# Will this change to a Trainium2 kernel pass its check?

The kernel runs 3 model parts in a row (mamba780, stable3, mt5d) on the 8 cores of one Trainium2 chip. It is written with Tile and Bass and kept as a source tree under src/, which a build step joins into one file. The check builds it, runs it in the instruction-level simulator with the race detector on, and compares the outputs with a reference. The source before the change passes.

## The change

~~~diff
--- a/src/common/stream.py
+++ b/src/common/stream.py
@@ -4,7 +4,7 @@
         self.tc, self.nc = tc, tc.nc
         self.ring = [tc.alloc_semaphore(f"load{i}") for i in range(DEPTH)]
         self.counts, self.issued, self.done = [0] * DEPTH, 0, None
-        self.gentle = False
+        self.flight = DEPTH
     def enter(self, done):
         self.counts, self.done = [0] * DEPTH, done
     def load(self, tensor, out, source):
@@ -12,8 +12,8 @@
         sem = self.ring[slot]
         if self.counts[slot]:
             self.nc.sync.wait_ge(sem, self.counts[slot])
-        before = (self.issued - 1) % DEPTH
-        if self.gentle and self.counts[before]:
+        before = (self.issued - self.flight) % DEPTH
+        if self.flight < DEPTH and self.counts[before]:
             self.nc.sync.wait_ge(self.ring[before], self.counts[before])
         self.nc.sync.dma_start(out=out, in_=source).then_inc(sem, 16)
         self.issued += 1
--- a/src/schedule.py
+++ b/src/schedule.py
@@ -30,10 +30,11 @@
         m_load.weights(g, m, ins, at, at.pid)
         s_load.cache(g, s.k, ins["stable3_k_past"], range(1))
         g.stream.vectors("s_vectors", nc.sync, s_load.vectors(s, ins))
-        s_load.cache(g, s.k, ins["stable3_k_past"], range(1, 7))
+        s_load.cache(g, s.k, ins["stable3_k_past"], range(1, 12))
         switch(g, LOG_EXP)
         at.ready = consts.build(g)
         at.cleared = links.clear(g, m)
+        queries.clear(g, s)
         masks.masks(g, s, at)
         conv.diagonals(g, m, at, range(3, 5), at.early, 7)
         m_norm.norm(g, m, at)
@@ -53,13 +54,13 @@
         switch(g, LOG_EXP)
     x.deal(m.every[:].bitcast(INT32), m.mine[:].bitcast(INT32), "R p S c -> S p R c")
     with g.section("turn a"):
-        turns.turn("ADADADADA")
+        turns.turn("ADADADADADADAD")
     with g.section("mamba out"):
         finish.finish(g, m, at)
     x.gather(m.y0[:], m.y[:], "R p c -> S p R c")
     nc.gpsimd.dma_start(out=by_core(outs[0][:, :]), in_=m.y0[:])
     with g.section("turn b"):
-        turns.turn("DADADADA")
+        turns.turn("ADADADA")
 def stable(g, m, s, t, at, x, ins, outs, turns):
     nc = g.nc
     with g.section("attention"):
@@ -67,46 +68,46 @@
         s_norm.stats(g, s, at, m.y0)
         nc.sync.wait_ge(g.dve.sem, at.arrived)
         weights = s_load.projections(g, s, ins)
-        turns.tickets = dict(enumerate(s_load.cache(g, s.k, ins["stable3_k_past"], range(7, 12)), 7))
+        turns.turn("DA")
         s_norm.norm(g, s, at, m.y0)
-        project.project(g, s, at, range(0, 5), weights)
+        turns.turn("ADA")
+        project.project(g, s, at, range(0, 1), weights)
+        turns.turn("DA")
+        project.project(g, s, at, range(1, 2), weights)
+        turns.turn("DA")
+        project.project(g, s, at, range(2, 5), weights)
         v_loads = s_load.cache(g, s.v, ins["stable3_v_past"], range(8))
         nc.sync.wait_ge(*own)
         nc.sync.wait_ge(g.pe.sem, at.h_read)
         v_loads += s_load.cache(g, s.v, ins["stable3_v_past"], range(8, 11))
         s_load.head_weights(g, s, ins, at.pid)
         v_loads += s_load.cache(g, s.v, ins["stable3_v_past"], range(11, 12))
-        g.stream.gentle = True
+        values.clear(g, s, at)
+        project.turn(g, s, at, 0)
+        queries.queries(g, s, at)
+        scores.scores(g, s, at, turns, 0)
+        scored = [at.scored]
+        project.turn(g, s, at, 1)
+        project.product(g, s, at)
+        softmax.new_scores(g, s, at)
+        scores.rows(g, s, at, 0, scored[0])
+        scores.scores(g, s, at, turns, 1)
+        scored.append(at.scored)
+        scores.scores(g, s, at, turns, 2)
+        softmax.powers(g, s, at, 0)
+        scores.rows(g, s, at, 1, scored[1])
+        softmax.weights(g, s, at, 0)
+        softmax.powers(g, s, at, 1)
+        scores.rows(g, s, at, 2, at.scored)
+        softmax.weights(g, s, at, 1)
+        softmax.powers(g, s, at, 2)
+        softmax.weights(g, s, at, 2)
+        nc.sync.wait_ge(g.pe.sem, at.scored)
+        g.stream.flight = 3
+        t_load.rows(g, ins, "mem", t.mem)
         for names, tiles in ((("w_q", "w_k", "w_v"), (t.wq, t.wk, t.wv)), (("w_ck", "w_cv", "w_cq"), (t.wck, t.wcv, t.wcq))):
             t_load.heads(g, ins, at.pid, names, tiles)
         s_load.rest_weights(g, s, ins, at.pid)
-        values.clear(g, s, at)
-        project.turn(g, s, at, 0)
-        queries.queries(g, s, at)
-        project.turn(g, s, at, 1)
-        project.product(g, s, at)
-        softmax.new_scores(g, s, at)
-        scores.scores(g, s, at, turns, 0)
-        first = at.scored
-        turns.turn("A")
-        scores.rows(g, s, at, 0, first)
-        softmax.powers(g, s, at, 0)
-        turns.turn("DA")
-        scores.scores(g, s, at, turns, 1)
-        second = at.scored
-        softmax.weights(g, s, at, 0)
-        turns.turn("A")
-        scores.rows(g, s, at, 1, second)
-        softmax.powers(g, s, at, 1)
-        turns.turn("AADA")
-        softmax.weights(g, s, at, 1)
-        turns.turn("DADAD")
-        scores.scores(g, s, at, turns, 2)
-        scores.rows(g, s, at, 2, at.scored)
-        softmax.powers(g, s, at, 2)
-        softmax.weights(g, s, at, 2)
-        nc.sync.wait_ge(g.pe.sem, at.scored)
-        t_load.rows(g, ins, "mem", t.mem)
         t_load.out_weights(g, ins, "w_o", t.wo)
         t_load.out_weights(g, ins, "w_co", t.wco)
         for name, tile in (("w_gate", t.wg), ("w_up", t.wu), ("w_down", t.wd)):
@@ -175,7 +176,7 @@
     x.gather(t.last[:], t.y[:], "R p c -> S p R c")
     nc.sync.dma_start(out=by_core(outs[2][:, :]), in_=t.last[:])
 def run(g, m, s, t, x, ins, outs):
-    at = SimpleNamespace(pb={}, st={}, diag={}, powers={})
+    at = SimpleNamespace(pb={}, st={}, diag={}, powers={}, qb={})
     m.g_o = g.vectors.add(ins["mamba780_g_o"])
     t.gains = [g.vectors.add(ins["mt5d_" + name]) for name in ("g_a", "g_c", "g_m")]
     turns = keys.Keys(g, s)
--- a/src/stable3/config.py
+++ b/src/stable3/config.py
@@ -17,6 +17,7 @@
 THIRDS, IN_THIRD = 3, 16
 SPAN = 32 * LOW
 HIDE = -1e30
+PAD = 112
 IN_TILE = 8
 IN_LOAD = 4
 TURNS = IN_TILE * ROW // 1024
--- a/src/stable3/masks.py
+++ b/src/stable3/masks.py
@@ -13,10 +13,7 @@
         one = p.by_head[:, a, :]
         dve.up(nc.vector.tensor_reduce(one, ident.rearrange("p (q a i l) -> p a l q i", q=2, a=2, l=2)[:, a], Axis.XY, Alu.add))
     side = dve.up(nc.vector.tensor_reduce(p.by_side[:], ident.rearrange("p (x l) -> p l x", l=2), Axis.X, Alu.add))
-    filled = pool.up(nc.gpsimd.memset(p.shift[:], 1.0))
-    nc.gpsimd.wait_ge(pool.sem, filled)
-    pool.up(nc.gpsimd.affine_select(p.shift[:], p.shift[:], [[1, 320]], Alu.is_equal, 0.0, base=-128, channel_multiplier=-1))
     pool.up(nc.gpsimd.memset(p.weights[:, :2], -2.0 / c.D))
     pool.up(nc.gpsimd.memset(p.weights[:, 2:], -1.0 / c.D))
-    g.finished(p.by_seq, p.third, p.by_pair, p.by_head, p.by_side, p.shift, p.weights, k.ident32)
+    g.finished(p.by_seq, p.third, p.by_pair, p.by_head, p.by_side, p.weights, k.ident32)
 
--- a/src/stable3/plan.py
+++ b/src/stable3/plan.py
@@ -17,9 +17,8 @@
             ("gb", [128, 2, c.KT], BF16), ("gain", [128, 2, c.KT], F32), ("turn", [c.B, 2, 2 * c.ROT], BF16),
             ("sums", [128, 3], F32), ("weights", [128, 3], F32), ("mean", [128, 1], F32), ("sq", [128, 2], F32), ("var", [128, 1], F32),
             ("log", [128, 1], F32), ("rstd", [128, 1], F32),
-            ("ht", [128, c.KT, c.B], BF16), ("qk", [c.B, 2, c.OWN], BF16), ("straight", [c.B, 2, c.HEADS, 2 * c.ROT], F32), ("swap", [c.B, 2, c.HEADS, 2, c.ROT], F32),
+            ("ht", [128, c.KT, c.B], BF16), ("q", [c.B, c.HEADS, 2 * c.PAD + c.HEAD], BF16), ("k_new", [c.B, c.HEADS, c.HEAD], BF16), ("straight", [c.B, 2, c.HEADS, 2 * c.ROT], F32), ("swap", [c.B, 2, c.HEADS, 2, c.ROT], F32),
             ("v_new", [c.B, c.OWN], BF16), ("s_new", [c.B, c.HEADS], F32),
-            ("qt", [c.HEAD, c.B, c.HEADS], BF16), ("shift", [c.HEAD, 320], BF16),
             ("new", [128, c.THIRDS], F32), ("top", [128, c.THIRDS], F32), ("shift_by", [128, c.THIRDS], F32), ("total", [128, c.THIRDS], F32),
             ("p_new", [128, c.THIRDS], F32), ("inverse", [128, c.THIRDS], F32),
             ("by_seq", [c.B, 2, 16], F32),
@@ -32,7 +31,7 @@
             take(r.rest, name, shape, dtype)
         work = r.third.again()
         for name, shape, dtype in (
-            ("product", [c.B, c.HEADS, c.HEAD], F32), ("s_spread", [c.B, 2, 2, 16, 2], F32), ("qb", [128, 12, c.PAIRS, 2 * c.HEADS], BF16),
+            ("product", [c.B, c.HEADS, c.HEAD], F32), ("s_spread", [c.B, 2, 2, 16, 2], F32), ("qb", [128, 12, c.HEADS, c.B], BF16),
             ("mask", [128, c.LOW, 2, 16], F32), ("st", [128, c.THIRDS, c.SPAN], F32), ("e", [128, c.THIRDS, c.SPAN], BF16), ("p", [128, c.THIRDS, c.SPAN], BF16),
             ("pb", [128, c.THIRDS, c.LOW, c.IN_THIRD, 2 * c.HEADS], BF16), ("p_spread", [128, c.THIRDS, 32], F32),
             ("new_diag", [c.B, c.HEADS, c.B], BF16), ("mix", [c.HEAD, c.HEADS, c.B], BF16),
--- a/src/stable3/project.py
+++ b/src/stable3/project.py
@@ -19,7 +19,7 @@
 def turn(g, p, at, i):
     nc, pe, act, dve = g.nc, g.pe, g.act, g.dve
     ps = g.arena.bank(2 + i)[:c.B, :c.OWN].rearrange("p (h e) -> p h e", h=c.HEADS)
-    out = p.qk[:, i].rearrange("p (h e) -> p h e", h=c.HEADS)
+    out = p.k_new[:] if i else p.q[:, :, c.PAD:c.PAD + c.HEAD]
     nc.vector.wait_ge(pe.sem, at.qkv)
     nc.vector.wait_ge(g.pool.sem, at.sin)
     shape = [c.B, c.HEADS, 2 * c.ROT]
@@ -30,13 +30,13 @@
     plain = dve.up(nc.vector.tensor_copy(out[:, :, 2 * c.ROT:], ps[:, :, 2 * c.ROT:]))
     nc.vector.wait_ge(dve.sem, crossed)
     at.turned = dve.up(nc.vector.tensor_tensor(out[:, :, :2 * c.ROT], p.straight[:, i], p.swap[:, i].rearrange("p h s r -> p h (s r)"), Alu.add))
-    g.finished(p.qk, p.turn, p.straight, p.swap, g.arena.pairs[1])
+    g.finished(p.k_new if i else p.q, p.turn, p.straight, p.swap, g.arena.pairs[1])
 def product(g, p, at):
     nc, pe, act, dve = g.nc, g.pe, g.act, g.dve
     nc.scalar.wait_ge(pe.sem, at.qkv)
     act.up(nc.scalar.copy(p.v_new[:], g.arena.bank(4)[:c.B, :c.OWN]))
     nc.vector.wait_ge(dve.sem, at.turned)
-    both = dve.up(nc.vector.tensor_tensor(p.product[:].rearrange("p h e -> p (h e)"), p.qk[:, 0], p.qk[:, 1], Alu.mult))
+    both = dve.up(nc.vector.tensor_tensor(p.product[:], p.q[:, :, c.PAD:c.PAD + c.HEAD], p.k_new[:], Alu.mult))
     nc.vector.wait_ge(dve.sem, both)
     summed = dve.up(nc.vector.tensor_reduce(p.s_new[:], p.product[:], Axis.X, Alu.add))
     nc.vector.wait_ge(dve.sem, summed)
@@ -44,5 +44,5 @@
     new = p.s_new[:].rearrange("p (a l) -> p a l", a=2).unsqueeze(2).to_broadcast(shape)
     for q in range(2):
         at.s_spread = dve.up(nc.vector.tensor_tensor(p.s_spread[:, q], p.by_seq[:, q].unsqueeze(1).unsqueeze(3).to_broadcast(shape), new, Alu.mult))
-    g.finished(p.v_new, p.qk, p.product, p.s_new, p.s_spread, p.by_seq, g.arena.pairs[2])
+    g.finished(p.v_new, p.q, p.k_new, p.product, p.s_new, p.s_spread, p.by_seq, g.arena.pairs[2])
 
--- a/src/stable3/queries.py
+++ b/src/stable3/queries.py
@@ -1,25 +1,26 @@
 from src.common.arena import BF16
 from src.stable3 import config as c
+ENGINES = "DADDAD"
+def clear(g, p):
+    g.pool.up(g.nc.gpsimd.memset(p.q[:], 0.0))
+    g.finished(p.q)
 def queries(g, p, at):
     nc, k, pe, act, dve = g.nc, g.consts, g.pe, g.act, g.dve
-    ps = g.arena.bank(5, BF16)[:c.HEAD, :c.HEADS * c.B]
+    shifts = [d for _, cut in c.CUTS for d in cut]
+    free = {}
     nc.tensor.wait_ge(dve.sem, at.turned)
-    for h in range(c.HEADS):
-        last = nc.tensor.transpose(ps[:, c.B * h:c.B * h + c.B], p.qk[:, 0, c.HEAD * h:c.HEAD * h + c.HEAD], k.ident[:c.B, :c.B])
-    done = pe.up(last)
-    nc.vector.wait_ge(pe.sem, done)
-    qt = dve.up(nc.vector.tensor_copy(p.qt[:], ps.rearrange("p (h b) -> p b h", h=c.HEADS)))
-    nc.tensor.wait_ge(dve.sem, qt)
-    free = [None, None]
-    for i, d in enumerate(d for _, cut in c.CUTS for d in cut):
-        side = i % 2
-        out = g.arena.bank(side)[:, :c.HEADS * c.B]
-        if free[side]:
-            nc.tensor.wait_ge(*free[side])
-        done = pe.up(nc.tensor.matmul(out, p.shift[:, 128 + d:256 + d], p.qt[:].rearrange("p b h -> p (b h)"), start=True, stop=True))
-        count, engine, copy = (act, nc.scalar, nc.scalar.copy) if side else (dve, nc.vector, nc.vector.tensor_copy)
+    for i, letter in enumerate(ENGINES):
+        bank = (0, 1, 5)[i % 3]
+        ps = g.arena.bank(bank, BF16)[:, :2 * c.HEADS * c.B]
+        if bank in free:
+            nc.tensor.wait_ge(*free[bank])
+        for j, d in enumerate(shifts[2 * i:2 * i + 2]):
+            for h in range(c.HEADS):
+                first = c.B * (c.HEADS * j + h)
+                last = nc.tensor.transpose(ps[:, first:first + c.B], p.q[:, h, c.PAD + d:c.PAD + d + 128], k.ident[:c.B, :c.B])
+        done = pe.up(last)
+        count, engine, copy = (act, nc.scalar, nc.scalar.copy) if letter == "A" else (dve, nc.vector, nc.vector.tensor_copy)
         engine.wait_ge(pe.sem, done)
-        free[side] = count.sem, count.up(copy(p.qb[:, i].rearrange("p m x -> p (m x)"), out))
-    at.qb = free
-    g.finished(p.qk, p.qt, p.shift, p.qb, k.ident, g.arena.pairs[0], g.arena.pairs[2])
+        free[bank] = at.qb[letter] = count.sem, count.up(copy(p.qb[:, 2 * i:2 * i + 2].rearrange("p i h b -> p (i h b)"), ps))
+    g.finished(p.q, p.qb, k.ident, g.arena.pairs[0], g.arena.pairs[2])
 
--- a/src/stable3/scores.py
+++ b/src/stable3/scores.py
@@ -2,7 +2,7 @@
 def scores(g, p, at, keys, n):
     nc, pe, dve = g.nc, g.pe, g.dve
     banks = g.arena.pairs[(1, 0, 1)[n]]
-    for ready in [*at.qb, *keys.turned.values()]:
+    for ready in [*at.qb.values(), *keys.turned.values()]:
         nc.tensor.wait_ge(*ready)
     if n == 1:
         nc.tensor.wait_ge(g.act.sem, at.new)
@@ -13,7 +13,7 @@
         tile, done = p.k[pair // c.IN_TILE], 0
         for j, (first, shifts) in enumerate(c.CUTS):
             count, chunk, col = len(shifts), 128 * (5 * (pair % c.IN_TILE) + j), 64 * i + 8 * first
-            last = nc.tensor.matmul(banks[:, col:col + 8 * count], tile[:, chunk:chunk + 128], p.qb[:, done:done + count, pair, :],
+            last = nc.tensor.matmul(banks[:, col:col + 8 * count], tile[:, chunk:chunk + 128], p.qb[:, done:done + count, :, 2 * pair:2 * pair + 2],
                                     start=(i % 8, j) == (0, 0), stop=(i % 8, j) == (7, 4), skip_group_check=True)
             done += count
     at.scored = pe.up(last)
@@ -24,7 +24,7 @@
     nc.vector.wait_ge(pe.sem, scored)
     for quarter in range(4):
         quad = slice(32 * quarter, 32 * quarter + 32)
-        src = banks[quad, :].rearrange("p (i s x l) -> p x s i l", s=c.LOW, x=4, l=2)[:, quarter]
+        src = banks[quad, :].rearrange("p (i s a l q) -> p q a s i l", s=c.LOW, a=2, l=2, q=2)[:, quarter // 2, quarter % 2]
         at.st[n] = dve.up(nc.vector.transpose(p.st[quad, n, :], src))
     g.finished(p.st, banks)
 
--- a/src/stable3/softmax.py
+++ b/src/stable3/softmax.py
@@ -6,7 +6,7 @@
     at.mask = dve.up(nc.vector.tensor_scalar(p.mask[:], p.by_side[:].unsqueeze(1).unsqueeze(3).to_broadcast([128, c.LOW, 2, 16]), -c.HIDE, c.HIDE, Alu.mult, Alu.add))
     ps = g.arena.bank(0)[:, :c.THIRDS]
     nc.tensor.wait_ge(dve.sem, at.s_spread)
-    nc.tensor.wait_ge(*at.qb[0])
+    nc.tensor.wait_ge(*at.qb["D"])
     done = pe.up(nc.tensor.matmul(ps, p.s_spread[:].rearrange("p q a i l -> p (q a i l)"), p.third[:], start=True, stop=True))
     nc.scalar.wait_ge(pe.sem, done)
     at.new = act.up(nc.scalar.copy(p.new[:], ps))
~~~

## Review

The change moves key turns, key loads, the query build and the third-phase loads. What order do the sections and the stable function of src/schedule.py have before the change, and which waits stand between the load groups?

~~~text
$ cat -n src/schedule.py | sed -n '1,80p'
1	from types import SimpleNamespace
2	from concourse import mybir
3	import concourse.bass as bass
4	from src.common import consts
5	from src.common.clock import warm
6	from src.common.tables import EXP_TANH, LOG_EXP, switch
7	from src.mamba780 import conv, decay, finish, gate, links, mix
8	from src.mamba780 import load as m_load
9	from src.mamba780 import norm as m_norm
10	from src.mt5d import add_out, cross_attention, forward, own_attention, prepare, source
11	from src.mt5d import load as t_load
12	from src.mt5d import norm as t_norm
13	from src.stable3 import config as sc
14	from src.stable3 import keys, masks, out, project, queries, scores, softmax, values
15	from src.stable3 import load as s_load
16	from src.stable3 import norm as s_norm
17	Engine = mybir.EngineType
18	ORDERED = {Engine.PE, Engine.Activation, Engine.DVE, Engine.Pool}
19	INT32 = mybir.dt.int32
20	def by_core(columns):
21	    return columns.rearrange("t (r c) -> t r c", r=8)
22	def mamba(g, m, s, t, at, x, ins, outs, turns):
23	    nc = g.nc
24	    with g.section("mamba in"):
25	        at.x = g.stream.vectors("m_x", nc.scalar, [(m.x, m.x[:], ins["mamba780_x"][:, :])])
26	        at.early = g.stream.vectors("m_early", nc.scalar, m_load.early(m, ins))
27	        at.rows = g.stream.vectors("rows", nc.scalar, g.vectors.loads)
28	        at.pid = nc.sync.partition_id()
29	        at.late = g.stream.vectors("m_late", nc.sync, m_load.late(m, ins, at.pid))
30	        m_load.weights(g, m, ins, at, at.pid)
31	        s_load.cache(g, s.k, ins["stable3_k_past"], range(1))
32	        g.stream.vectors("s_vectors", nc.sync, s_load.vectors(s, ins))
33	        s_load.cache(g, s.k, ins["stable3_k_past"], range(1, 7))
34	        switch(g, LOG_EXP)
35	        at.ready = consts.build(g)
36	        at.cleared = links.clear(g, m)
37	        masks.masks(g, s, at)
38	        conv.diagonals(g, m, at, range(3, 5), at.early, 7)
39	        m_norm.norm(g, m, at)
40	        decay.steps(g, m, at)
41	        switch(g, EXP_TANH)
42	        conv.diagonals(g, m, at, range(0, 3), at.late, 6)
43	        at.pair = conv.conv(g, m, at, m.w_pair, at.w_pair, (3, 2), (4, 5))
44	        decay.fade(g, m, at)
45	        at.vectors = g.vectors.turn(g, at.rows, 7)
46	        gate.gate(g, m, at)
47	        links.links(g, m, at)
48	        conv.skips(g, m, at)
49	        at.val = conv.conv(g, m, at, m.w_val, at.w_val, (0, 3), (6, 7))
50	        links.weighted(g, m, at)
51	        mix.mix(g, m, at)
52	        mix.parts(g, m, at)
53	        switch(g, LOG_EXP)
54	    x.deal(m.every[:].bitcast(INT32), m.mine[:].bitcast(INT32), "R p S c -> S p R c")
55	    with g.section("turn a"):
56	        turns.turn("ADADADADA")
57	    with g.section("mamba out"):
58	        finish.finish(g, m, at)
59	    x.gather(m.y0[:], m.y[:], "R p c -> S p R c")
60	    nc.gpsimd.dma_start(out=by_core(outs[0][:, :]), in_=m.y0[:])
61	    with g.section("turn b"):
62	        turns.turn("DADADADA")
63	def stable(g, m, s, t, at, x, ins, outs, turns):
64	    nc = g.nc
65	    with g.section("attention"):
66	        own = s_load.residual(g, s, m.y0, nc.gpsimd.partition_id())
67	        s_norm.stats(g, s, at, m.y0)
68	        nc.sync.wait_ge(g.dve.sem, at.arrived)
69	        weights = s_load.projections(g, s, ins)
70	        turns.tickets = dict(enumerate(s_load.cache(g, s.k, ins["stable3_k_past"], range(7, 12)), 7))
71	        s_norm.norm(g, s, at, m.y0)
72	        project.project(g, s, at, range(0, 5), weights)
73	        v_loads = s_load.cache(g, s.v, ins["stable3_v_past"], range(8))
74	        nc.sync.wait_ge(*own)
75	        nc.sync.wait_ge(g.pe.sem, at.h_read)
76	        v_loads += s_load.cache(g, s.v, ins["stable3_v_past"], range(8, 11))
77	        s_load.head_weights(g, s, ins, at.pid)
78	        v_loads += s_load.cache(g, s.v, ins["stable3_v_past"], range(11, 12))
79	        g.stream.gentle = True
80	        for names, tiles in ((("w_q", "w_k", "w_v"), (t.wq, t.wk, t.wv)), (("w_ck", "w_cv", "w_cq"), (t.wck, t.wcv, t.wcq))):
~~~

The order before the change is printed for lines 1 to 80 of src/schedule.py, with key loads 0 to 6 early and 7 to 11 behind at.arrived. How does src/stable3/keys.py turn a key tile, which tickets does it wait for, and which banks does it use?

~~~text
$ cat -n src/stable3/keys.py | sed -n '1,60p'
1	from src.common.arena import BF16
2	from src.common.clock import warm
3	from src.stable3 import config as c
4	class Keys:
5	    def __init__(self, g, p):
6	        self.g, self.p, self.count, self.free, self.turned, self.open = g, p, 0, [None, None], {}, None
7	        self.tickets = {}
8	    def turn(self, engines, warm_bank=None):
9	        g = self.g
10	        nc, pe, act, dve = g.nc, g.pe, g.act, g.dve
11	        if self.open is not g.open:
12	            self.open, self.free, self.turned = g.open, [None, None], {}
13	        start = self.count // c.TURNS
14	        for letter in engines:
15	            tile, at = self.p.k[self.count // c.TURNS], self.count % c.TURNS
16	            flat = tile[:, 1024 * at:1024 * at + 1024]
17	            for load in {0: (2 * (self.count // c.TURNS),), 2: (2 * (self.count // c.TURNS) + 1,)}.get(at, ()):
18	                if load in self.tickets:
19	                    nc.tensor.wait_ge(*self.tickets[load])
20	            side = self.count % 2
21	            ps = g.arena.bank(6 + side, BF16)
22	            if self.free[side]:
23	                nc.tensor.wait_ge(*self.free[side])
24	            for i in range(8):
25	                last = nc.tensor.transpose(ps[:, 128 * i:128 * i + 128], flat[:, 128 * i:128 * i + 128], g.consts.ident[:])
26	            done = pe.up(last)
27	            if warm_bank is not None:
28	                warm(g, warm_bank, 2)
29	            count, engine, copy = (act, nc.scalar, nc.scalar.copy) if letter == "A" else (dve, nc.vector, nc.vector.tensor_copy)
30	            engine.wait_ge(pe.sem, done)
31	            self.free[side] = self.turned[letter] = count.sem, count.up(copy(flat, ps))
32	            self.count += 1
33	        g.finished(g.consts.ident, g.arena.pairs[3], *self.p.k[start:-(-self.count // c.TURNS)])
~~~

keys.py turns on banks 6 and 7 with waits from tickets only for listed loads. The hazards are the read of bank 3 by project.turn 1 after scores 0, banks 6 and 7 of the turns, lost tickets and flight. Which banks do src/stable3/scores.py matmuls write for third 0?

~~~text
$ cat -n src/stable3/scores.py | sed -n '1,40p'
1	from src.stable3 import config as c
2	def scores(g, p, at, keys, n):
3	    nc, pe, dve = g.nc, g.pe, g.dve
4	    banks = g.arena.pairs[(1, 0, 1)[n]]
5	    for ready in [*at.qb, *keys.turned.values()]:
6	        nc.tensor.wait_ge(*ready)
7	    if n == 1:
8	        nc.tensor.wait_ge(g.act.sem, at.new)
9	    elif n == 2:
10	        nc.tensor.wait_ge(dve.sem, at.st[0])
11	    for i in range(c.IN_THIRD):
12	        pair = c.IN_THIRD * n + i
13	        tile, done = p.k[pair // c.IN_TILE], 0
14	        for j, (first, shifts) in enumerate(c.CUTS):
15	            count, chunk, col = len(shifts), 128 * (5 * (pair % c.IN_TILE) + j), 64 * i + 8 * first
16	            last = nc.tensor.matmul(banks[:, col:col + 8 * count], tile[:, chunk:chunk + 128], p.qb[:, done:done + count, pair, :],
17	                                    start=(i % 8, j) == (0, 0), stop=(i % 8, j) == (7, 4), skip_group_check=True)
18	            done += count
19	    at.scored = pe.up(last)
20	    g.finished(p.qb, *p.k[2 * n:2 * n + 2], banks)
21	def rows(g, p, at, n, scored):
22	    nc, pe, dve = g.nc, g.pe, g.dve
23	    banks = g.arena.pairs[(1, 0, 1)[n]]
24	    nc.vector.wait_ge(pe.sem, scored)
25	    for quarter in range(4):
26	        quad = slice(32 * quarter, 32 * quarter + 32)
27	        src = banks[quad, :].rearrange("p (i s x l) -> p x s i l", s=c.LOW, x=4, l=2)[:, quarter]
28	        at.st[n] = dve.up(nc.vector.transpose(p.st[quad, n, :], src))
29	    g.finished(p.st, banks)
~~~

scores.py line 4 gives pairs[1] to third 0, and with line 15 columns 64*i + 8*first for i 0 to 15 the matmuls reach both its banks, 2 and 3; for third 0 the function itself adds no waits but those on at.qb and keys.turned. Which banks does src/stable3/project.py fill with the projections, and which does turn(1) read?

~~~text
$ cat -n src/stable3/project.py | sed -n '1,48p'
1	from concourse import mybir
2	from src.stable3 import config as c
3	Act, Alu, Axis = mybir.ActivationFunctionType, mybir.AluOpType, mybir.AxisListType
4	def project(g, p, at, groups, tickets):
5	    nc, pe, act, dve = g.nc, g.pe, g.act, g.dve
6	    if 0 in groups:
7	        nc.tensor.wait_ge(dve.sem, at.ht_dve)
8	        nc.tensor.wait_ge(act.sem, at.ht_act)
9	    for kt in range(c.GROUP * groups.start, c.GROUP * groups.stop):
10	        if kt % c.GROUP == 0:
11	            for ticket in tickets[kt // c.GROUP]:
12	                nc.tensor.wait_ge(*ticket)
13	        tile = p.w[kt // c.GROUP]
14	        for i in range(3):
15	            last = nc.tensor.matmul(g.arena.bank(2 + i)[:c.B, :c.OWN], p.ht[:, kt, :], tile[:, i, kt % c.GROUP, :],
16	                                    start=kt == 0, stop=kt == c.KT - 1)
17	    at.qkv = pe.up(last)
18	    g.finished(p.ht, *p.w[groups.start:groups.stop], *g.arena.pairs[1:3])
19	def turn(g, p, at, i):
20	    nc, pe, act, dve = g.nc, g.pe, g.act, g.dve
21	    ps = g.arena.bank(2 + i)[:c.B, :c.OWN].rearrange("p (h e) -> p h e", h=c.HEADS)
22	    out = p.qk[:, i].rearrange("p (h e) -> p h e", h=c.HEADS)
23	    nc.vector.wait_ge(pe.sem, at.qkv)
24	    nc.vector.wait_ge(g.pool.sem, at.sin)
25	    shape = [c.B, c.HEADS, 2 * c.ROT]
26	    dve.up(nc.vector.tensor_tensor(p.straight[:, i], ps[:, :, :2 * c.ROT], p.turn[:, 0, :].unsqueeze(1).to_broadcast(shape), Alu.mult))
27	    for s in range(2):
28	        sin = p.turn[:, 1, c.ROT * s:c.ROT * (s + 1)].unsqueeze(1).to_broadcast([c.B, c.HEADS, c.ROT])
29	        crossed = dve.up(nc.vector.tensor_tensor(p.swap[:, i, :, s, :], ps[:, :, c.ROT * (1 - s):c.ROT * (2 - s)], sin, Alu.mult))
30	    plain = dve.up(nc.vector.tensor_copy(out[:, :, 2 * c.ROT:], ps[:, :, 2 * c.ROT:]))
31	    nc.vector.wait_ge(dve.sem, crossed)
32	    at.turned = dve.up(nc.vector.tensor_tensor(out[:, :, :2 * c.ROT], p.straight[:, i], p.swap[:, i].rearrange("p h s r -> p h (s r)"), Alu.add))
33	    g.finished(p.qk, p.turn, p.straight, p.swap, g.arena.pairs[1])
34	def product(g, p, at):
35	    nc, pe, act, dve = g.nc, g.pe, g.act, g.dve
36	    nc.scalar.wait_ge(pe.sem, at.qkv)
37	    act.up(nc.scalar.copy(p.v_new[:], g.arena.bank(4)[:c.B, :c.OWN]))
38	    nc.vector.wait_ge(dve.sem, at.turned)
39	    both = dve.up(nc.vector.tensor_tensor(p.product[:].rearrange("p h e -> p (h e)"), p.qk[:, 0], p.qk[:, 1], Alu.mult))
40	    nc.vector.wait_ge(dve.sem, both)
41	    summed = dve.up(nc.vector.tensor_reduce(p.s_new[:], p.product[:], Axis.X, Alu.add))
42	    nc.vector.wait_ge(dve.sem, summed)
43	    shape = [c.B, 2, 16, 2]
44	    new = p.s_new[:].rearrange("p (a l) -> p a l", a=2).unsqueeze(2).to_broadcast(shape)
45	    for q in range(2):
46	        at.s_spread = dve.up(nc.vector.tensor_tensor(p.s_spread[:, q], p.by_seq[:, q].unsqueeze(1).unsqueeze(3).to_broadcast(shape), new, Alu.mult))
47	    g.finished(p.v_new, p.qk, p.product, p.s_new, p.s_spread, p.by_seq, g.arena.pairs[2])
~~~

project.py line 21 gives turn(1) bank 3, written at line 15 and never copied elsewhere in the lines read, so the changed order lets scores 0 meet it without a printed wait. Where are section, finished and the open attribute defined?

~~~text
$ grep -rnE 'def (section|finished|up|turn|wait|vectors|loads|enter|warm)\b|class |tile_critical|\.open\b' src
src/stable3/project.py:19:def turn(g, p, at, i):
src/stable3/plan.py:3:class Plan:
src/stable3/load.py:3:def vectors(p, ins):
src/stable3/keys.py:4:class Keys:
src/stable3/keys.py:6:        self.g, self.p, self.count, self.free, self.turned, self.open = g, p, 0, [None, None], {}, None
src/stable3/keys.py:8:    def turn(self, engines, warm_bank=None):
src/stable3/keys.py:11:        if self.open is not g.open:
src/stable3/keys.py:12:            self.open, self.free, self.turned = g.open, [None, None], {}
src/mamba780/plan.py:3:class Plan:
src/common/clock.py:3:def warm(g, bank, count):
src/common/section.py:1:class Count:
src/common/section.py:4:    def up(self, instruction):
src/common/section.py:8:class Program:
src/common/section.py:12:        self.open = None
src/common/section.py:13:    def section(self, name):
src/common/section.py:15:    def finished(self, *tensors):
src/common/section.py:18:                self.open.done.setdefault((count.sem, count.n), []).extend(t[:] for t in tensors)
src/common/section.py:19:class Section:
src/common/section.py:22:        self.guard = program.tc.tile_critical(name=name, done=self.done)
src/common/section.py:27:        p.open = self
src/common/section.py:32:        self.program.open = None
src/common/arena.py:5:class Region:
src/common/arena.py:21:class Arena:
src/common/stream.py:2:class Stream:
src/common/stream.py:8:    def enter(self, done):
src/common/stream.py:23:    def vectors(self, name, engine, loads, *sources):
src/common/consts.py:4:class Consts:
src/common/vectors.py:3:class Vectors:
src/common/vectors.py:14:    def turn(self, g, ticket, bank):
src/common/exchange.py:2:class Exchange:
src/mt5d/source.py:3:class Source:
src/mt5d/source.py:6:    def turn(self, engines):
src/mt5d/plan.py:3:class Plan:
src/build.py:43:class Module:
src/build.py:112:            self.edit(n.lineno, line.index(n.name.encode(), line.index(b"class " if isinstance(n, ast.ClassDef) else b"def ", n.col_offset) + 4), n.name, self.prefix + n.name)
~~~

Sections are built in src/common/section.py by tc.tile_critical with a done table, and finished at line 15 adds tensors to that table. Does finished order anything between two engines inside one section?

~~~text
$ cat -n src/common/section.py | sed -n '1,50p'
1	class Count:
2	    def __init__(self, tc, name):
3	        self.sem, self.n = tc.alloc_semaphore(name), 0
4	    def up(self, instruction):
5	        instruction.then_inc(self.sem, 1)
6	        self.n += 1
7	        return self.n
8	class Program:
9	    def __init__(self, tc, arena, consts, vectors, stream):
10	        self.tc, self.nc, self.arena, self.consts, self.vectors, self.stream = tc, tc.nc, arena, consts, vectors, stream
11	        self.pe, self.act, self.dve, self.pool = (Count(tc, n) for n in ("pe", "act", "dve", "pool"))
12	        self.open = None
13	    def section(self, name):
14	        return Section(self, name)
15	    def finished(self, *tensors):
16	        for count in (self.pe, self.act, self.dve, self.pool):
17	            if count.n:
18	                self.open.done.setdefault((count.sem, count.n), []).extend(t[:] for t in tensors)
19	class Section:
20	    def __init__(self, program, name):
21	        self.program, self.done = program, {}
22	        self.guard = program.tc.tile_critical(name=name, done=self.done)
23	    def __enter__(self):
24	        p = self.program
25	        for count in (p.pe, p.act, p.dve, p.pool):
26	            count.n = 0
27	        p.open = self
28	        p.stream.enter(self.done)
29	        self.guard.__enter__()
30	        return self
31	    def __exit__(self, *error):
32	        self.program.open = None
33	        return self.guard.__exit__(*error)
~~~

section.py lines 15 to 18 only fill the done table of the open section, and lines 25 and 26 restart counts at 0 on each entry; no lines there order engines inside one. Which banks and waits does src/stable3/norm.py use around the two new turns, against banks 6 and 7 of keys.py line 21?

~~~text
$ cat -n src/stable3/norm.py | sed -n '1,60p'
1	from concourse import mybir
2	from src.common.arena import BF16
3	from src.stable3 import config as c
4	Act, Alu, Axis = mybir.ActivationFunctionType, mybir.AluOpType, mybir.AxisListType
5	def stats(g, p, at, y0):
6	    nc, k, act, dve, pool = g.nc, g.consts, g.act, g.dve, g.pool
7	    x = y0[:].rearrange("p r c -> p (r c)")
8	    at.sin = pool.up(nc.gpsimd.tensor_scalar(p.turn[:, 1, :c.ROT], p.turn[:, 1, :c.ROT], -1.0, None, Alu.mult))
9	    at.gain = pool.up(nc.gpsimd.tensor_copy(p.gain[:], p.gb[:]))
10	    sums = at.arrived = dve.up(nc.vector.tensor_reduce(p.sums[:], x.rearrange("p (i c) -> p i c", i=3), Axis.X, Alu.add))
11	    nc.vector.wait_ge(dve.sem, sums)
12	    mean = dve.up(nc.vector.scalar_tensor_tensor(p.sums[:], p.sums[:], 1.0, p.weights[:], Alu.mult, Alu.mult, accum_out=p.mean[:]))
13	    nc.scalar.wait_ge(dve.sem, mean)
14	    for i, span in enumerate((slice(0, c.REPEAT), slice(c.REPEAT, c.INNER))):
15	        squares = act.up(nc.scalar.activation(p.h[:, span], x[:, span], Act.Square, bias=p.mean[:], accum_out=p.sq[:, i:i + 1]))
16	    nc.vector.wait_ge(act.sem, squares)
17	    var = dve.up(nc.vector.scalar_tensor_tensor(p.var[:], p.sq[:, 0:1], 2.0, p.sq[:, 1:2], Alu.mult, Alu.add))
18	    nc.scalar.wait_ge(dve.sem, var)
19	    log = act.up(nc.scalar.activation(p.log[:], p.var[:], Act.Ln, scale=1.0 / c.D, bias=k.eps6[:]))
20	    nc.scalar.wait_ge(act.sem, log)
21	    at.rstd = act.up(nc.scalar.activation(p.rstd[:], p.log[:], Act.Exp, scale=-0.5))
22	    g.finished(y0, p.sums, p.weights, p.mean, p.h, p.sq, p.var, p.log, p.rstd, p.turn, p.gain, p.gb, k.eps6)
23	def norm(g, p, at, y0):
24	    nc, k, pe, act, dve, pool = g.nc, g.consts, g.pe, g.act, g.dve, g.pool
25	    x = y0[:].rearrange("p r c -> p (r c)")
26	    nc.vector.wait_ge(act.sem, at.rstd)
27	    for out, cols in ((slice(0, c.INNER), slice(0, c.INNER)), (slice(c.INNER, c.D), slice(0, c.REPEAT))):
28	        at.h = dve.up(nc.vector.tensor_scalar(p.h[:, out], x[:, cols], p.mean[:], p.rstd[:], Alu.add, Alu.mult))
29	    nc.tensor.wait_ge(dve.sem, at.h)
30	    nc.vector.wait_ge(pool.sem, at.gain)
31	    nc.scalar.wait_ge(pool.sem, at.gain)
32	    for bank, tiles in ((0, range(0, 6)), (1, range(6, 14)), (5, range(14, c.KT))):
33	        ps = g.arena.bank(bank, BF16)
34	        for i, kt in enumerate(tiles):
35	            turned = nc.tensor.transpose(ps[:, 128 * i:128 * i + 128], p.h[:, kt::c.KT], k.ident[:])
36	        at.h_read = pe.up(turned)
37	        (nc.scalar if bank == 1 else nc.vector).wait_ge(pe.sem, at.h_read)
38	        for i, kt in enumerate(tiles):
39	            src, gain, bias = ps[:, 128 * i + 32:128 * i + 128], p.gain[:, 0, kt:kt + 1], p.gain[:, 1, kt:kt + 1]
40	            if bank == 1:
41	                at.ht_act = act.up(nc.scalar.activation(p.ht[:, kt, :], src, Act.Identity, scale=gain, bias=bias))
42	            else:
43	                at.ht_dve = dve.up(nc.vector.tensor_scalar(p.ht[:, kt, :], src, gain, bias, Alu.mult, Alu.add))
44	    g.finished(y0, p.mean, p.h, p.rstd, p.gain, p.ht, k.ident, g.arena.pairs[0], g.arena.pairs[2])
~~~

norm.py line 32 uses banks 0, 1 and 5 and project.py waits on at.ht_dve and at.ht_act, so turns on banks 6 and 7 do not meet norm. The unclosed hazards are bank 3, the softmax order, lost tickets and flight. Which banks, tiles and waits does src/stable3/softmax.py use in new_scores, powers and weights, against the changed order of scores 1 and 2?

~~~text
$ cat -n src/stable3/softmax.py | sed -n '1,60p'
1	from concourse import mybir
2	from src.stable3 import config as c
3	Act, Alu, Axis = mybir.ActivationFunctionType, mybir.AluOpType, mybir.AxisListType
4	def new_scores(g, p, at):
5	    nc, pe, act, dve = g.nc, g.pe, g.act, g.dve
6	    at.mask = dve.up(nc.vector.tensor_scalar(p.mask[:], p.by_side[:].unsqueeze(1).unsqueeze(3).to_broadcast([128, c.LOW, 2, 16]), -c.HIDE, c.HIDE, Alu.mult, Alu.add))
7	    ps = g.arena.bank(0)[:, :c.THIRDS]
8	    nc.tensor.wait_ge(dve.sem, at.s_spread)
9	    nc.tensor.wait_ge(*at.qb[0])
10	    done = pe.up(nc.tensor.matmul(ps, p.s_spread[:].rearrange("p q a i l -> p (q a i l)"), p.third[:], start=True, stop=True))
11	    nc.scalar.wait_ge(pe.sem, done)
12	    at.new = act.up(nc.scalar.copy(p.new[:], ps))
13	    g.finished(p.s_spread, p.third, p.new, p.by_side, p.mask, g.arena.pairs[0])
14	def powers(g, p, at, n):
15	    nc, act, dve = g.nc, g.act, g.dve
16	    one = slice(n, n + 1)
17	    nc.vector.wait_ge(dve.sem, max(at.st[n], at.mask))
18	    nc.vector.wait_ge(act.sem, at.new)
19	    top = dve.up(nc.vector.tensor_tensor_reduce(p.st[:, n, :], p.st[:, n, :], p.mask[:].rearrange("p s l i -> p (s l i)"), 1.0, p.new[:, one],
20	                                                Alu.add, Alu.max, p.top[:, one]))
21	    nc.vector.wait_ge(dve.sem, top)
22	    shift = dve.up(nc.vector.tensor_scalar(p.shift_by[:, one], p.top[:, one], -c.SCALE, None, Alu.mult))
23	    nc.scalar.wait_ge(dve.sem, shift)
24	    act.up(nc.scalar.activation(p.e[:, n, :], p.st[:, n, :], Act.Exp, bias=p.shift_by[:, one], scale=c.SCALE, accum_out=p.total[:, one]))
25	    at.powers[n] = act.up(nc.scalar.activation(p.p_new[:, one], p.new[:, one], Act.Exp, bias=p.shift_by[:, one], scale=c.SCALE))
26	    g.finished(p.top, p.st, p.mask, p.shift_by, p.e, p.total, p.p_new, p.new)
27	def weights(g, p, at, n):
28	    nc, act, dve, pool = g.nc, g.act, g.dve, g.pool
29	    one = slice(n, n + 1)
30	    nc.vector.wait_ge(act.sem, at.powers[n])
31	    total = dve.up(nc.vector.tensor_tensor(p.total[:, one], p.total[:, one], p.p_new[:, one], Alu.add))
32	    nc.vector.wait_ge(dve.sem, total)
33	    inverse = dve.up(nc.vector.reciprocal(p.inverse[:, one], p.total[:, one]))
34	    nc.vector.wait_ge(dve.sem, inverse)
35	    scaled = dve.up(nc.vector.tensor_scalar(p.p[:, n, :], p.e[:, n, :], p.inverse[:, one], None, Alu.mult))
36	    at.p_new = dve.up(nc.vector.tensor_tensor(p.p_new[:, one], p.p_new[:, one], p.inverse[:, one], Alu.mult))
37	    nc.vector.wait_ge(dve.sem, scaled)
38	    nc.vector.wait_ge(pool.sem, at.pb_zero)
39	    for quarter in range(4):
40	        quad = slice(32 * quarter, 32 * quarter + 32)
41	        at.pb[n] = dve.up(nc.vector.transpose(p.pb[quad, n, :, :, 2 * quarter:2 * quarter + 2], p.p[quad, n, :].rearrange("p (s x) -> p s x", s=c.LOW)))
42	    g.finished(p.e, p.total, p.p_new, p.inverse, p.p, p.pb)
~~~

stream.py waits for a slot's earlier count before its next load, and softmax.py line 9 and scores.py lines 5 to 8 show at.qb and at.new closing banks 0 and 1. How does the library's race detector judge PSUM accesses: by ordering through semaphores, or by simulated time alone?

~~~text
$ grep -rnE '[Rr]ace.?[Dd]etect|data race|happens.before|vector clock' lib/concourse
(library or docs, not printed)
~~~

Bank 3 stays open between scores 0 and project.turn(1). What do the documents say of the race detector?

~~~text
$ grep -rnE '[Rr]ace|happens.before' docs
(library or docs, not printed)
~~~

The search in lib pointed to race_detector.pyi lines 75 to 112 with a sender clock, which suggests ordering by clocks. What does the head of race_detector.pyi say about how two accesses are judged ordered?

~~~text
$ cat -n lib/concourse/race_detector.pyi | sed -n '1,75p'
(library or docs, not printed)
~~~

It is open whether Tile adds a wait for bank 3 inside a critical section. Which lines of the Tile page in docs describe what critical sections leave to the author?

~~~text
$ grep -rnE tile_critical docs/trainium-docs/programming-models/02-tile.md
(library or docs, not printed)
~~~

By line 118 of the Tile page, the instructions of a section's body get no waits from Tile between one another. By race_detector.pyi lines 44 to 47, accesses of two engines to the same PSUM bank and quadrant conflict if no order holds between them, even where one of them is a read. Does the check report bank 3?

## Verdict

1. The change puts scores.scores third 0 ahead of project.turn(1), so matmuls may run while the key projection is still being read.
2. project.py lines 14 to 16 leave that projection in bank 3; lines 21 and 26 to 30 read it on nc.vector in turn(1). scores.py lines 4 and 15 to 17 write pairs[1], banks 2 and 3, through nc.tensor for third 0.
3. Before, queries already preceded turn(1), but product and new_scores followed it: nc.tensor waited on at.s_spread (softmax.py line 8), a later nc.vector count than turn(1), before the matmuls of scores 0.
4. Now scores.py line 5 waits on at.qb and keys.turned, counts of DVE and Activation copies that stand ahead of turn(1); turn(1) waits on at.qkv, at.sin and its own counts. By line 118 of the Tile page, Tile puts no waits of its own between the instructions of one section's body, so nothing orders the two.
5. Closed: norm banks 0, 1, 5 against turn banks 6, 7 (norm.py 32, keys.py 21); stream slots (stream.py 13 and 14); score layout, quarter = 2q+a as before.
6. Open with small weight: section-entry waits for the early key loads, taken from Tile's done table without its code being read.
7. The bank 3 conflict weighs most and likely is reported as a race.

Forecast: data race.

## The check

~~~text
tile_stack_mamba780_stable3_mt5d.py: 43 modules, 1533 lines
E   concourse.bass_interp.WorkerRaceCondition: Worker process crashed during simulation: 1 (exit code 1), 2 (exit code 1), 3 (exit code 1), 4 (exit code 1), 5 (exit code 1), 6 (exit code 1), 7 (exit code 1), 8 (exit code 1)
E   Worker 1 raised bass_rust.PsumBankConflict: PSUM bank conflict (core 0): PE WRITE(pair1) and the earlier DVE READ(pair1) both use PSUM bank 3, partitions 0-31, and nothing orders them: the earlier instruction is DVE instruction #94 and engine PE is only synchronized with DVE instructions through #90. Two engines may not access one 2048-byte PSUM bank within the same 32-partition quadrant at the same time, reads included and whether or not their bytes overlap (here partitions 0-95 on DVE and 0-127 on PE): the bank is one single-ported RAM per partition and the hardware does not arbitrate. On trn2 the NEFF runs to completion and NRT reports TRAINIUM_NC_ERROR_TYPE_PSUM_COLLISION (NRT_EXEC_COMPLETED_WITH_ERR, code 1004), a colliding read can return corrupted data and a colliding Activation or DVE write is mostly dropped; measured for every pairing of a PE write, an Activation read or write and a DVE read or write in one block, clean across quadrants and across banks. Order the two with a semaphore wait, or put them on different banks. (neuron-cc's scheduler fences such pairs, in a pa
E   Prior Instruction I-1462 : DVE TensorCopy out=[dt.bfloat16@timed_kernel/s_k_new_188_set+20:[[320, 96], [80, 4], [1, 60]]] in=[dt.float32@pair1_set+532:[[1024, 96], [80, 4], [1, 60]]]  update:S[dve]++1 layer=timed_kernel
E   Current Instruction I-1417 :  PE Matmult out=[dt.float32@pair1_set+512:[[1024, 128], [1, 16]]] in=[dt.bfloat16@timed_kernel/s_qb_208_set+16:[[4608, 128], [96, 8], [1, 2]], dt.bfloat16@timed_kernel/s_k1_156_set:[[5120, 128], [1, 128]]] start_tensor_calc=True stop_tensor_calc=False tile_size=(128, 128) tile_position=(0, 0)  layer=timed_kernel
E   Prior READ AP: PhysicalAccessPattern(ap=[[1024, 96], [80, 4], [1, 60]], offset=532, dtype=dt.float32, dynamic_ap_info=None, memref='pair1', memsetref='pair1_set', shape_register=None, bass_ap=None)
E   Current WRITE AP: PhysicalAccessPattern(ap=[[1024, 128], [1, 16]], offset=512, dtype=dt.float32, dynamic_ap_info=None, memref='pair1', memsetref='pair1_set', shape_register=None, bass_ap=None)
E   Prior Instruction Traceback:
E     File "test_sim_stack_mamba780_stable3_mt5d.py", line 1161, in test_tile_stack_mamba780_stable3_mt5d
E       _rtest()
E     File "test_sim_stack_mamba780_stable3_mt5d.py", line 867, in test_tile_stack_mamba780_stable3_mt5d
E       _ret = tile_stack_mamba780_stable3_mt5d_kernel(tc, ins, outs)
E     File "src/main.py:33, in tile_stack_mamba780_stable3_mt5d_kernel
E       schedule__run(g, m, s, t, common_exchange__Exchange(cc), ins, outs)
E     File "src/schedule.py:184, in schedule__run
E       src = schedule__stable(g, m, s, t, at, x, ins, outs, turns)
E     File "src/schedule.py:90, in schedule__stable
E       stable3_project__turn(g, s, at, 1)
E     File "src/stable3/project.py:30, in stable3_project__turn
E       plain = dve.up(nc.vector.tensor_copy(out[:, :, 2 * stable3_config__ROT:], ps[:, :, 2 * stable3_config__ROT:]))
E   Current Instruction Traceback:
E     File "test_sim_stack_mamba780_stable3_mt5d.py", line 1161, in test_tile_stack_mamba780_stable3_mt5d
E       _rtest()
E     File "test_sim_stack_mamba780_stable3_mt5d.py", line 867, in test_tile_stack_mamba780_stable3_mt5d
E       _ret = tile_stack_mamba780_stable3_mt5d_kernel(tc, ins, outs)
E     File "src/main.py:33, in tile_stack_mamba780_stable3_mt5d_kernel
E       schedule__run(g, m, s, t, common_exchange__Exchange(cc), ins, outs)
E     File "src/schedule.py:184, in schedule__run
E       src = schedule__stable(g, m, s, t, at, x, ins, outs, turns)
E     File "src/schedule.py:88, in schedule__stable
E       stable3_scores__scores(g, s, at, turns, 0)
E     File "src/stable3/scores.py:16, in stable3_scores__scores
E       last = nc.tensor.matmul(banks[:, col:col + 8 * count], tile[:, chunk:chunk + 128], p.qb[:, done:done + count, :, 2 * pair:2 * pair + 2],
E   (The other workers' errors are in this exception's `raised`, and on stderr.)
1 failed
~~~

## Finding the cause

The check named the bank 3 conflict: PE matmul at scores.py line 16 against the DVE copy at project.py line 30, with PE synchronized only through DVE #90. Which exact lines of the changed src/schedule.py hold the order of queries, scores 0 and project.turn(1)?

~~~text
$ cat -n src/schedule.py | sed -n '66,116p'
66	    with g.section("attention"):
67	        own = s_load.residual(g, s, m.y0, nc.gpsimd.partition_id())
68	        s_norm.stats(g, s, at, m.y0)
69	        nc.sync.wait_ge(g.dve.sem, at.arrived)
70	        weights = s_load.projections(g, s, ins)
71	        turns.turn("DA")
72	        s_norm.norm(g, s, at, m.y0)
73	        turns.turn("ADA")
74	        project.project(g, s, at, range(0, 1), weights)
75	        turns.turn("DA")
76	        project.project(g, s, at, range(1, 2), weights)
77	        turns.turn("DA")
78	        project.project(g, s, at, range(2, 5), weights)
79	        v_loads = s_load.cache(g, s.v, ins["stable3_v_past"], range(8))
80	        nc.sync.wait_ge(*own)
81	        nc.sync.wait_ge(g.pe.sem, at.h_read)
82	        v_loads += s_load.cache(g, s.v, ins["stable3_v_past"], range(8, 11))
83	        s_load.head_weights(g, s, ins, at.pid)
84	        v_loads += s_load.cache(g, s.v, ins["stable3_v_past"], range(11, 12))
85	        values.clear(g, s, at)
86	        project.turn(g, s, at, 0)
87	        queries.queries(g, s, at)
88	        scores.scores(g, s, at, turns, 0)
89	        scored = [at.scored]
90	        project.turn(g, s, at, 1)
91	        project.product(g, s, at)
92	        softmax.new_scores(g, s, at)
93	        scores.rows(g, s, at, 0, scored[0])
94	        scores.scores(g, s, at, turns, 1)
95	        scored.append(at.scored)
96	        scores.scores(g, s, at, turns, 2)
97	        softmax.powers(g, s, at, 0)
98	        scores.rows(g, s, at, 1, scored[1])
99	        softmax.weights(g, s, at, 0)
100	        softmax.powers(g, s, at, 1)
101	        scores.rows(g, s, at, 2, at.scored)
102	        softmax.weights(g, s, at, 1)
103	        softmax.powers(g, s, at, 2)
104	        softmax.weights(g, s, at, 2)
105	        nc.sync.wait_ge(g.pe.sem, at.scored)
106	        g.stream.flight = 3
107	        t_load.rows(g, ins, "mem", t.mem)
108	        for names, tiles in ((("w_q", "w_k", "w_v"), (t.wq, t.wk, t.wv)), (("w_ck", "w_cv", "w_cq"), (t.wck, t.wcv, t.wcq))):
109	            t_load.heads(g, ins, at.pid, names, tiles)
110	        s_load.rest_weights(g, s, ins, at.pid)
111	        t_load.out_weights(g, ins, "w_o", t.wo)
112	        t_load.out_weights(g, ins, "w_co", t.wco)
113	        for name, tile in (("w_gate", t.wg), ("w_up", t.wu), ("w_down", t.wd)):
114	            t_load.rows(g, ins, name, tile)
115	        for n in range(sc.THIRDS):
116	            values.values(g, s, at, v_loads, n)
~~~

Lines 87 to 91 of src/schedule.py show that the changed order puts scores 0 at line 88 ahead of project.turn(1) at line 90, as the tracebacks of both instructions say. Does the check pass once turn(1) is ahead of scores 0 and nc.tensor waits for its last count?

PsumBankConflict names the DVE copy of project.py line 30, which reads the key projection in bank 3, and the PE matmul of scores.py line 16, which writes bank 3 at pair1 offset 512. PE is synchronized with DVE through #90, while the copy is #94. The change moved scores.scores third 0 to src/schedule.py line 88, ahead of project.turn(1) at line 90. scores.py line 5 waits on at.qb and keys.turned, counts of DVE and Activation copies that stand ahead of turn(1). Before the change the matmuls followed new_scores, whose wait on at.s_spread at softmax.py line 8 came after turn(1). The patch puts turn(1) in front and lets nc.tensor wait for at.turned in third 0; scores still start before product and new_scores.

~~~diff
--- a/src/schedule.py
+++ b/src/schedule.py
@@ -85,9 +85,9 @@
         values.clear(g, s, at)
         project.turn(g, s, at, 0)
         queries.queries(g, s, at)
+        project.turn(g, s, at, 1)
         scores.scores(g, s, at, turns, 0)
         scored = [at.scored]
-        project.turn(g, s, at, 1)
         project.product(g, s, at)
         softmax.new_scores(g, s, at)
         scores.rows(g, s, at, 0, scored[0])
--- a/src/stable3/scores.py
+++ b/src/stable3/scores.py
@@ -4,7 +4,9 @@
     banks = g.arena.pairs[(1, 0, 1)[n]]
     for ready in [*at.qb.values(), *keys.turned.values()]:
         nc.tensor.wait_ge(*ready)
-    if n == 1:
+    if n == 0:
+        nc.tensor.wait_ge(dve.sem, at.turned)
+    elif n == 1:
         nc.tensor.wait_ge(g.act.sem, at.new)
     elif n == 2:
         nc.tensor.wait_ge(dve.sem, at.st[0])
~~~

The check likely passes. The matmuls of third 0 wait until the DVE count at.turned of turn(1), which is issued after the reads of bank 3. No cycle appears, since turn(1) waits on at.qkv, at.sin and earlier DVE counts. A second fault hidden behind this conflict remains possible, with small weight.

~~~text
tile_stack_mamba780_stable3_mt5d.py: 43 modules, 1535 lines
Relative error of output 0 in the simulator: 3.768e-03
Relative error of output 1 in the simulator: 4.822e-03
Relative error of output 2 in the simulator: 7.800e-03
1 passed
~~~

The fix was run again with one part left out at a time (lines of the changed kernel):
- src/schedule.py:88: needed; without it: E   concourse.bass_interp.WorkerFailure: Worker process crashed during simulation: 1 (exit code 1), 2 (exit code 1), 3 (exit code 1), 4 (exit code 1), 5 (exit code 1), 6 (exit code 1), 7 (exit code 1)
- src/schedule.py:90: needed; without it: E   concourse.bass_interp.WorkerRaceCondition: Worker process crashed during simulation: 1 (exit code 1), 2 (exit code 1), 3 (exit code 1), 4 (exit code 1), 5 (exit code 1), 6 (exit code 1), 7 (exit c
- src/stable3/scores.py:7: needed; without it: E   concourse.bass_interp.WorkerRaceCondition: Worker process crashed during simulation: 1 (exit code 1), 2 (exit code 1), 3 (exit code 1), 4 (exit code 1), 5 (exit code 1), 6 (exit code 1), 7 (exit c

## Why

In the changed src/schedule.py, scores.scores for third 0 (line 88) stands ahead of project.turn(1) (line 90). Its PE matmuls write pair1, bank 3 included, and project.py line 30 reads the key projection from bank 3 on DVE. The check raised PsumBankConflict: nothing ordered the two, the copy being DVE #94 and PE synchronized with DVE only through #90. The patch moved turn(1) ahead and made PE wait for at.turned; the check passed. With only that wait left out, the run ended in WorkerRaceCondition; its printed line breaks off before any bank.

In these versions, third 0 held where PE had first waited on a DVE count later than turn(1)'s bank 3 reads (at.s_spread before the change, at.turned in the passing version), and the changed version failed where PE's waits covered only earlier DVE instructions.

Read before the verdict: src/schedule.py:1-80, src/stable3/keys.py:1-60, src/stable3/scores.py:1-40, src/stable3/project.py:1-48, src/common/section.py:1-50, src/stable3/norm.py:1-60, src/stable3/softmax.py:1-60, lib/concourse/race_detector.pyi:1-75.
